# Will this change to a Trainium2 kernel pass its check?

The kernel runs 3 model parts in a row (gemma1b, dsv2, olmo1) on the 8 cores of one Trainium2 chip. It is written with Tile and Bass and kept as a source tree under src/, which a build step joins into one file. The check builds it, runs it in the instruction-level simulator with the race detector on, and compares the outputs with a reference. The source before the change passes.

## The change

~~~diff
--- a/src/common/stream.py
+++ b/src/common/stream.py
@@ -3,7 +3,7 @@
     def __init__(self, tc):
         self.tc, self.turn, self.flow = tc, 0, 0
         self.sems = [tc.alloc_semaphore(f"stream{i}") for i in range(self.DEPTH)]
-        self.flows = [tc.alloc_semaphore(f"flow{i}") for i in range(self.WINDOW)]
+        self.flows = [[tc.alloc_semaphore(f"flow{i}{s}") for s in range(self.WINDOW)] for i in range(2)]
         self.left, self.ticks, self.need = tc.alloc_semaphore("left"), 0, 0
     def sent(self, lanes):
         with lanes.section("sent", []) as s:
@@ -12,24 +12,39 @@
         self.ticks += 1
     def gate(self):
         self.need = self.ticks
-    def _issue(self, name, sem, queue, loads):
+    def batch(self, *loads, queue=None):
+        queue = queue or self.tc.nc.sync
+        sem = self.sems[self.turn % self.DEPTH]
+        loads = list(loads)
         tensors = list({id(load[0]): load[0] for load in loads}.values())
-        with self.tc.tile_critical(name=name, done={(sem, 16 * len(loads)): [t[:] for t in tensors]}):
+        with self.tc.tile_critical(name=f"load{self.turn}", done={(sem, 16 * len(loads)): [t[:] for t in tensors]}):
+            for tensor, source, *dst in loads:
+                queue.dma_start(dst[0] if dst else tensor[:], source).then_inc(sem, 16)
+        self.turn += 1
+    def run(self, *loads):
+        queue, counts, last, done = self.tc.nc.sync, [0] * self.WINDOW, {}, {}
+        sems = self.flows[self.flow % 2]
+        self.flow += 1
+        with self.tc.tile_critical(name=f"flow{self.flow}", done=done):
             if self.need:
                 queue.wait_ge(self.left, self.need)
                 self.need = 0
-            for tensor, source, *dst in loads:
-                queue.dma_start(dst[0] if dst else tensor[:], source).then_inc(sem, 16)
-    def batch(self, *loads, queue=None):
-        self._issue(f"load{self.turn}", self.sems[self.turn % self.DEPTH], queue or self.tc.nc.sync, list(loads))
-        self.turn += 1
-    def run(self, batches):
-        for loads in batches:
+            j = 0
             for tensor, source, *dst in loads:
                 dst = dst[0] if dst else tensor[:]
                 step = source.shape[1] if len(source.shape) < 3 else max(1, self.PIECE // (2 * source.shape[2]))
                 for at in range(0, source.shape[1], step):
-                    piece = slice(at, min(at + step, source.shape[1]))
-                    self._issue(f"flow{self.flow}", self.flows[self.flow % self.WINDOW], self.tc.nc.sync, [(tensor, source[:, piece], dst[:, piece])])
-                    self.flow += 1
+                    piece, s = slice(at, min(at + step, source.shape[1])), j % self.WINDOW
+                    if counts[s]:
+                        queue.wait_ge(sems[s], counts[s])
+                    queue.dma_start(dst[:, piece], source[:, piece]).then_inc(sems[s], 16)
+                    counts[s] += 16
+                    last[id(tensor)] = (tensor, {**last.get(id(tensor), (0, {}))[1], s: counts[s]})
+                    j += 1
+            for tensor, ends in last.values():
+                for s, count in ends.items():
+                    done.setdefault((sems[s], count), []).append(tensor[:])
+            for s, count in enumerate(counts):
+                if count:
+                    done.setdefault((sems[s], count), [])
 
--- a/src/schedule.py
+++ b/src/schedule.py
@@ -56,7 +56,8 @@
     for loads in ([norm], [wk0], [wk1], gains):
         stream.batch(*loads, queue=nc.scalar)
     rows = g_entry.own_rows(env.ins, g, pid), g_entry.query_rows(env.ins, g, pid)
-    stream.run(([rows[0]], setup.own_angles(env.ins, t, pid), [wv], [rows[1]], [wq], setup.query_angles(env.ins, env.c, t, pid)))
+    for loads in ([rows[0]], setup.own_angles(env.ins, t, pid), [wv], [rows[1]], [wq], setup.query_angles(env.ins, env.c, t, pid)):
+        stream.batch(*loads)
     setup.identity(nc, env.lanes, env.c, t)
     with Round(tc, [g.kvall[:], g.ysums0[:], g.ysums1[:], g.hall0[:], g.hall1[:], g.hallc[:]]) as r:
         g_entry.own(env, g, t)
@@ -66,12 +67,12 @@
         r.gather(0, g.kvo[:])
         stream.sent(env.lanes)
         stream.gate()
-        stream.run(([wo], *([load] for load in g_layer.lift_loads(env, g))))
+        stream.run(wo, *g_layer.lift_loads(env, g))
         setup.fill_queries(nc, env.lanes, env.arena, env.c, t)
         setup.mask(nc, env.lanes, env.c, t)
         g_queries.run(env, g)
         more, lowers = d_layer.attention_loads(env, d), g_layer.lower_loads(env, g)
-        stream.run(([more["w_kv"]], *lowers, [more["w_q"]]))
+        stream.run(more["w_kv"], *lowers[0], *lowers[1], more["w_q"])
         g_entry.residual(env, g)
         g_scores.run(env, g)
         setup.load_rest(nc, env.ins, env.c, t)
@@ -79,7 +80,7 @@
         r.scatter(1, g.yhead0[:])
         r.scatter(2, g.yhead1[:])
         d_ffn.prepare(env, d.gate0, d.gate1, d.up0, d.up1)
-        stream.run(([more["w_lift"]], [more["w_o"]], *([load] for load in d_layer.lift_loads(env, d))))
+        stream.run(more["w_lift"], more["w_o"], *d_layer.lift_loads(env, d))
         g_attn_out.run(env, g)
         r.gather(3, g.h20[:])
         r.gather(4, g.h21[:])
@@ -106,18 +107,18 @@
         nc.scalar.preload_act_table_set(GELU)
         g_ffn.lift_piece(env, g, 4, 7, banks=(3, 4, 6))
         d_ffn.prepare_lower(env, d)
-        stream.run(d_layer.lower_loads(env, d))
+        stream.run(*(load for half in d_layer.lower_loads(env, d) for load in half))
         nc.scalar.preload_act_table_set(LOG_EXP)
         d_queries.squares(env, d)
         d_queries.products(env, d, 0)
         d_queries.products(env, d, 1)
-        stream.run([load] for load in more["k"])
+        stream.run(*more["k"])
         d_queries.turn(env, d)
         d_keys.rotary(env, d)
         d_keys.run(env, d)
     env.nc.gpsimd.tensor_copy(env.c.y0t[:, :, :OWN], d.y0a[:])
     d_scores.run(env, d)
-    stream.run((more["qkv"][:1], more["qkv"][2:]))
+    stream.run(more["qkv"][0], more["qkv"][2])
 def dsv2_out(env, d, g, o):
     stream, more = env.stream, o_layer.loads(env, o)
     with Round(env.tc, [d.sumsx[:], d.sums0[:], d.sums1[:], d.hall2a[:], d.hall2b0[:], d.hall2b1[:], g.sumsb[:]]) as r:
@@ -127,13 +128,13 @@
         r.scatter(1, d.part0[:])
         d_mix.products(env, d, 1)
         r.scatter(2, d.part1[:])
-        stream.run((more["qkv"][1:2],))
+        stream.run(more["qkv"][1])
         g_ffn.lower_piece(env, g, 0, 4)
         d_attn_out.run(env, d, False)
         r.gather(3, d.h2a[:])
         g_ffn.lower_piece(env, g, 4, 9)
         r.scatter(6, g.partb[:])
-        stream.run((more["v"],))
+        stream.run(*more["v"])
         d_attn_out.run(env, d, True)
         r.gather(4, d.h2b0[:])
         r.gather(5, d.h2b1[:])
@@ -157,7 +158,7 @@
         g_output.own(env, g, y0)
         r.to_rank0(6, g.nat[:48, :], g_output.place(y0))
         d_ffn.lift_piece(env, d, 3, 6)
-        env.stream.run((o_layer.loads(env, o)["wo"],))
+        env.stream.run(*o_layer.loads(env, o)["wo"])
         nc.scalar.preload_act_table_set(LOG_EXP)
         d_fold.first(env, d)
         o_cache.run(env, o, 0)
~~~

## Review

The diff rewrites Stream.run in src/common/stream.py so that one critical section issues many DMA pieces over per-flow semaphores. What are DEPTH, WINDOW and PIECE, and how do the old _issue, sent and gate work?

~~~text
$ cat -n src/common/stream.py | sed -n '1,40p'
1	class Stream:
2	    DEPTH, WINDOW, PIECE = 8, 4, 2048
3	    def __init__(self, tc):
4	        self.tc, self.turn, self.flow = tc, 0, 0
5	        self.sems = [tc.alloc_semaphore(f"stream{i}") for i in range(self.DEPTH)]
6	        self.flows = [tc.alloc_semaphore(f"flow{i}") for i in range(self.WINDOW)]
7	        self.left, self.ticks, self.need = tc.alloc_semaphore("left"), 0, 0
8	    def sent(self, lanes):
9	        with lanes.section("sent", []) as s:
10	            s.pool.up(self.tc.nc.gpsimd.nop())
11	            self.tc.nc.gpsimd.nop().then_inc(self.left, 1)
12	        self.ticks += 1
13	    def gate(self):
14	        self.need = self.ticks
15	    def _issue(self, name, sem, queue, loads):
16	        tensors = list({id(load[0]): load[0] for load in loads}.values())
17	        with self.tc.tile_critical(name=name, done={(sem, 16 * len(loads)): [t[:] for t in tensors]}):
18	            if self.need:
19	                queue.wait_ge(self.left, self.need)
20	                self.need = 0
21	            for tensor, source, *dst in loads:
22	                queue.dma_start(dst[0] if dst else tensor[:], source).then_inc(sem, 16)
23	    def batch(self, *loads, queue=None):
24	        self._issue(f"load{self.turn}", self.sems[self.turn % self.DEPTH], queue or self.tc.nc.sync, list(loads))
25	        self.turn += 1
26	    def run(self, batches):
27	        for loads in batches:
28	            for tensor, source, *dst in loads:
29	                dst = dst[0] if dst else tensor[:]
30	                step = source.shape[1] if len(source.shape) < 3 else max(1, self.PIECE // (2 * source.shape[2]))
31	                for at in range(0, source.shape[1], step):
32	                    piece = slice(at, min(at + step, source.shape[1]))
33	                    self._issue(f"flow{self.flow}", self.flows[self.flow % self.WINDOW], self.tc.nc.sync, [(tensor, source[:, piece], dst[:, piece])])
34	                    self.flow += 1
~~~

DEPTH is 8, WINDOW 4, PIECE 2048; the old run opened one critical section per piece with done set before entry, while the new one fills done inside the block. Where is tile_critical defined?

~~~text
$ grep -rnE 'tile_critical|done_sem|critical_done|\bdone\b' lib/concourse
(library or docs, not printed)
~~~

The diff of src/schedule.py changes the calls of stream.run and stream.batch. Which loads, queues and sections surround the first hunks, and how many batches are issued?

~~~text
$ cat -n src/schedule.py | sed -n '28,96p'
28	import src.olmo1.plan as o_plan
29	import src.olmo1.scores as o_scores
30	import src.olmo1.token as o_token
31	from src.common import setup
32	from src.common.consts import GELU, LOG_EXP, SILU
33	from src.common.env import Env
34	from src.common.exchange import Round, on_rank0
35	from src.dsv2.config import FOLDED, OWN, SPLIT
36	def run(tc, ins, outs, stack):
37	    env = Env(tc, ins, stack)
38	    nc = env.nc
39	    g = env.arena.lay("gemma", g_plan.TABLE)
40	    d = env.arena.lay("dsv2", d_plan.TABLE)
41	    o = env.arena.lay("olmo", o_plan.TABLE)
42	    t = setup.place(nc, env.arena)
43	    with tc.manual_schedule():
44	        gemma_attention(env, g, d, t)
45	        gemma_ffn(env, g, d)
46	        dsv2_attention(env, d, g, o)
47	        dsv2_out(env, d, g, o)
48	        dsv2_ffn(env, d, g, o)
49	        tail(env, g, d, o, outs)
50	def gemma_attention(env, g, d, t):
51	    nc, tc, stream = env.nc, env.tc, env.stream
52	    wk0, wk1, wq, wv, wo = g_layer.attention_loads(env, g)
53	    nc.scalar.preload_act_table_set(LOG_EXP)
54	    pid = nc.sync.partition_id()
55	    norm, *gains = setup.first_gains(env.ins, t)
56	    for loads in ([norm], [wk0], [wk1], gains):
57	        stream.batch(*loads, queue=nc.scalar)
58	    rows = g_entry.own_rows(env.ins, g, pid), g_entry.query_rows(env.ins, g, pid)
59	    stream.run(([rows[0]], setup.own_angles(env.ins, t, pid), [wv], [rows[1]], [wq], setup.query_angles(env.ins, env.c, t, pid)))
60	    setup.identity(nc, env.lanes, env.c, t)
61	    with Round(tc, [g.kvall[:], g.ysums0[:], g.ysums1[:], g.hall0[:], g.hall1[:], g.hallc[:]]) as r:
62	        g_entry.own(env, g, t)
63	        setup.fill_gains(nc, env.lanes, env.arena, env.c, t)
64	        setup.fill_own(nc, env.lanes, env.arena, env.c, t)
65	        g_keys.run(env, g, t)
66	        r.gather(0, g.kvo[:])
67	        stream.sent(env.lanes)
68	        stream.gate()
69	        stream.run(([wo], *([load] for load in g_layer.lift_loads(env, g))))
70	        setup.fill_queries(nc, env.lanes, env.arena, env.c, t)
71	        setup.mask(nc, env.lanes, env.c, t)
72	        g_queries.run(env, g)
73	        more, lowers = d_layer.attention_loads(env, d), g_layer.lower_loads(env, g)
74	        stream.run(([more["w_kv"]], *lowers, [more["w_q"]]))
75	        g_entry.residual(env, g)
76	        g_scores.run(env, g)
77	        setup.load_rest(nc, env.ins, env.c, t)
78	        g_mix.run(env, g)
79	        r.scatter(1, g.yhead0[:])
80	        r.scatter(2, g.yhead1[:])
81	        d_ffn.prepare(env, d.gate0, d.gate1, d.up0, d.up1)
82	        stream.run(([more["w_lift"]], [more["w_o"]], *([load] for load in d_layer.lift_loads(env, d))))
83	        g_attn_out.run(env, g)
84	        r.gather(3, g.h20[:])
85	        r.gather(4, g.h21[:])
86	        r.gather(5, g.h2c[:])
87	        setup.fill_rest(nc, env.lanes, env.arena, env.c, t)
88	def gemma_ffn(env, g, d):
89	    d_keys.prepare(env, d)
90	    keys = d_layer.fold_kv(env, d, lambda i: range(3 * i - 12, 3 * i - 9) if i >= 4 else ())
91	    queries = d_layer.fold_q(env, d, lambda i: (i - 2,) if 2 <= i < 8 else range(6, 9) if i == 8 else ())
92	    g_ffn.first(env, g, keys, queries)
93	def dsv2_attention(env, d, g, o):
94	    nc, tc, stream = env.nc, env.tc, env.stream
95	    more = o_layer.loads(env, o)
96	    with Round(tc, [g.sumsa0[:], g.sumsa1[:], d.yall0[:], d.yall1[:], d.latall[:]]) as r:
~~~

The listing of src/schedule.py showed four batches on the scalar queue before six more that the change would issue as batches; that is ten over DEPTH 8. The grep placed tile_critical at lib/concourse/tile_rust.pyi line 849. What does it say about done?

~~~text
$ cat -n lib/concourse/tile_rust.pyi | sed -n '845,922p'
(library or docs, not printed)
~~~

The diff passes loads from other modules to run and batch, and run slices each source and destination. Which functions in src return loads, and which files define or call the stream?

~~~text
$ grep -rnE 'def [a-z_]*(loads|rows|angles|gains)\b|stream\.|_loads\(|tile_critical' src
src/olmo1/layer.py:2:def loads(env, m):
src/gemma1b/output.py:5:def rows(env, m):
src/gemma1b/layer.py:2:def rows(env, name):
src/gemma1b/layer.py:4:def attention_loads(env, m):
src/gemma1b/layer.py:8:def lift_loads(env, m):
src/gemma1b/layer.py:11:def lower_loads(env, m):
src/gemma1b/entry.py:6:def own_rows(ins, m, pid):
src/gemma1b/entry.py:8:def query_rows(ins, m, pid):
src/schedule.py:52:    wk0, wk1, wq, wv, wo = g_layer.attention_loads(env, g)
src/schedule.py:57:        stream.batch(*loads, queue=nc.scalar)
src/schedule.py:59:    stream.run(([rows[0]], setup.own_angles(env.ins, t, pid), [wv], [rows[1]], [wq], setup.query_angles(env.ins, env.c, t, pid)))
src/schedule.py:67:        stream.sent(env.lanes)
src/schedule.py:68:        stream.gate()
src/schedule.py:69:        stream.run(([wo], *([load] for load in g_layer.lift_loads(env, g))))
src/schedule.py:73:        more, lowers = d_layer.attention_loads(env, d), g_layer.lower_loads(env, g)
src/schedule.py:74:        stream.run(([more["w_kv"]], *lowers, [more["w_q"]]))
src/schedule.py:82:        stream.run(([more["w_lift"]], [more["w_o"]], *([load] for load in d_layer.lift_loads(env, d))))
src/schedule.py:109:        stream.run(d_layer.lower_loads(env, d))
src/schedule.py:114:        stream.run([load] for load in more["k"])
src/schedule.py:120:    stream.run((more["qkv"][:1], more["qkv"][2:]))
src/schedule.py:130:        stream.run((more["qkv"][1:2],))
src/schedule.py:136:        stream.run((more["v"],))
src/schedule.py:160:        env.stream.run((o_layer.loads(env, o)["wo"],))
src/common/stream.py:17:        with self.tc.tile_critical(name=name, done={(sem, 16 * len(loads)): [t[:] for t in tensors]}):
src/common/order.py:64:        self.ctx = self.tc.tile_critical(name=self.name, done=self.done)
src/common/setup.py:34:def first_gains(ins, t):
src/common/setup.py:39:def own_angles(ins, t, pid):
src/common/setup.py:43:def query_angles(ins, c, t, pid):
src/common/setup.py:60:def gains(nc, dve, c, got, first, last):
src/common/setup.py:64:def fill_gains(nc, lanes, arena, c, t):
src/common/leave.py:2:def rows(nc, s, banks, ident, src, tokens, tiles, out, first=()):
src/dsv2/output.py:5:def rows(env, m, half, every, place):
src/dsv2/layer.py:3:def rows(env, name):
src/dsv2/layer.py:5:def attention_loads(env, m):
src/dsv2/layer.py:35:def lift_loads(env, m):
src/dsv2/layer.py:41:def lower_loads(env, m):
~~~

The stub lines 849-855 give just the signature of tile_critical, with done as a map; the src grep shows two places that open it, src/common/stream.py line 17 and src/common/order.py line 64. What do the docs pages say on done and on semaphores shared between critical sections?

~~~text
$ grep -rnE 'done=|done\b.*(semaphore|critical|count)|(clear|reset|reuse|count).*critical|critical.*(clear|reset|semaphore)' docs
(library or docs, not printed)
~~~

The grep listed src/dsv2/layer.py lines 3, 5, 35 and 41 as the makers of the dsv2 loads. What shapes do they have (a tuple of loads, or one load), which the new starred and nested calls depend on, and which tiles do they fill?

~~~text
$ cat -n src/dsv2/layer.py | sed -n '1,50p'
1	from src.common.consts import ACT, ALU, gain
2	from src.dsv2.config import GEMMA_TILES as G, TILES
3	def rows(env, name):
4	    return env.ins["dsv2_" + name].rearrange("(k p) n -> p k n", p=128)
5	def attention_loads(env, m):
6	    return {name: (w, rows(env, name)) for w, name in ((m.wkv, "w_kv"), (m.wq, "w_q"), (m.lift, "w_lift"), (m.wo, "w_o"))}
7	def _fold(nc, s, m, c, w, k, freed, parts):
8	    g = lambda k: gain(c, "dsv2_g_a")[:, k : k + 1]
9	    if k + G < TILES:
10	        term = m.wtmp[:, k % 2, : w.shape[2]]
11	        if k - 2 in freed:
12	            nc.scalar.wait_ge(s.dve.sem, freed[k - 2])
13	        nc.vector.wait_ge(s.act.sem, s.act.up(nc.scalar.activation(term, w[:, k + G, :], ACT.Copy, scale=g(k + G))))
14	    for to, columns in parts:
15	        if k + G < TILES:
16	            ins = nc.vector.scalar_tensor_tensor(to, columns(w[:, k, :]), g(k), columns(term), ALU.mult, ALU.add)
17	        else:
18	            ins = nc.vector.tensor_scalar(to, columns(w[:, k, :]), g(k), None, ALU.mult)
19	        freed[k] = s.dve.up(ins)
20	def fold_kv(env, m, tiles):
21	    freed = {}
22	    def work(s, i):
23	        for k in tiles(i):
24	            rotary = m.wkr[:, k, :].rearrange("p (r e) -> p r e", r=2), lambda ap: ap[:, 512:576].unsqueeze(1).to_broadcast([128, 2, 64])
25	            _fold(env.nc, s, m, env.c, m.wkv, k, freed, [(m.wkv[:, k, :512], lambda ap: ap[:, :512]), rotary])
26	    return (m.wkv, m.wkr, m.wtmp, env.c.gain), work
27	def fold_q(env, m, tiles):
28	    freed = {}
29	    heads = lambda ap: ap.rearrange("p (h e) -> p h e", h=2)
30	    def work(s, i):
31	        for k in tiles(i):
32	            rotary = heads(m.wqr[:, k, :]), lambda ap: heads(ap)[:, :, 128:192]
33	            _fold(env.nc, s, m, env.c, m.wq, k, freed, [(heads(m.wq[:, k, :])[:, :, :128], lambda ap: heads(ap)[:, :, :128]), rotary])
34	    return (m.wq, m.wqr, m.wtmp, env.c.gain), work
35	def lift_loads(env, m):
36	    out = []
37	    for name, tensors in (("w_gate", (m.gate0, m.gate1)), ("w_up", (m.up0, m.up1))):
38	        for i, t in enumerate(tensors):
39	            out.append((t, rows(env, name)[:, 8 * i : 8 * i + 8, :], t[:, : 8 * 684].rearrange("p (k n) -> p k n", k=8)))
40	    return out
41	def lower_loads(env, m):
42	    out = []
43	    for i, t in enumerate((m.down0, m.down1)):
44	        down = env.ins["dsv2_w_down"][:, 1024 * i : 1024 * i + 1024]
45	        out.append([(t, down[:640, :].rearrange("(k p) n -> p k n", p=128), t[:, :5, :]), (t, down[640:, :], t[:44, 5, :])])
46	    return out
~~~

Lines 4-46 of src/dsv2/layer.py showed single loads for attention_loads and lift_loads and a list of two loads per half for lower_loads, with a first w_down piece of 1024 columns. The docs grep pointed to 02-tile.md lines 118-160. How are several keys per tile, sharing, entry waits and in-section waits treated there?

~~~text
$ cat -n docs/trainium-docs/programming-models/02-tile.md | sed -n '116,172p'
(library or docs, not printed)
~~~

The src grep listed setup.first_gains at src/common/setup.py line 34, own_angles at 39 and query_angles at 43; the changed calls unpack own_angles and query_angles into batch. What tiles and source shapes do they load?

~~~text
$ cat -n src/common/setup.py | sed -n '1,80p'
1	import numpy as np
2	from concourse import bass, mybir
3	from src.common.arena import BF16, F32, WEIGHT, half
4	from src.common.consts import ALU, FAR, GAINS, LATER, ROWS
5	from src.common import tables
6	I32 = mybir.dt.int32
7	AT = WEIGHT + 138752
8	TEMPS = {
9	    "grow": (AT, [128, 128], BF16),
10	    "norm": (AT + 11520, [128, 9], BF16),
11	    "norm32": (AT + 11552, [128, 9], F32),
12	    "key1": (AT + 256, [128, 8, 48], I32),
13	    "diag": (AT + 1792, [128, 128], I32),
14	    "late": (AT + 8448, [128, 2, 384], BF16),
15	    "own": (AT + 3328, [128, 2, 128], BF16),
16	    "query": (AT + 7424, [128, 2, 2, 128], BF16),
17	    "turns": (AT + 3840, [128, 256], F32),
18	    "grow2": (AT + 4864, [128, 128], BF16),
19	    "key2": (AT + 5120, [128, 8, 32], I32),
20	    "cs2": (AT + 6144, [128, 2, 2, 32], BF16),
21	    "cs2r": (AT + 6400, [128, 2, 2, 4, 32], BF16),
22	}
23	def place(nc, arena):
24	    t = arena.lay("setup", TEMPS)
25	    t.tables = nc.inline_tensor(np.concatenate([tables.quarter_turn(32), tables.quarter_turn(64)], axis=1), "tables32")
26	    t.where = nc.inline_tensor(tables.positions(), "positions32")
27	    return t
28	def identity(nc, lanes, c, t):
29	    with lanes.section("setup.ident", [c.ident, c.ident32, t.diag, t.key1]) as s:
30	        nc.vector.wait_ge(s.pool.sem, s.pool.up(nc.gpsimd.iota(t.diag[:], [[1, 128]], base=0, channel_multiplier=-1)))
31	        s.dve.up(nc.vector.tensor_scalar(c.ident[:], t.diag[:], 0.0, None, ALU.is_equal))
32	        s.dve.up(nc.vector.tensor_scalar(c.ident32[:], t.diag[:], 0.0, None, ALU.is_equal))
33	        s.pool.up(nc.gpsimd.iota(t.key1[:], [[1, 8], [8, 48]], base=0, channel_multiplier=0))
34	def first_gains(ins, t):
35	    yield t.norm, ins["gemma1b_g_a"].rearrange("(p k) -> p k", k=9)
36	    for name, (first, rows, _, _) in GAINS.items():
37	        if 0 < first < LATER:
38	            yield t.grow, ins[name].rearrange("(r d) -> r d", d=128), t.grow[first - 9 : first - 9 + rows, :]
39	def own_angles(ins, t, pid):
40	    for i, name in enumerate(("cos", "sin")):
41	        mine = ins["gemma1b_" + name].rearrange("(j c) d -> c j d", c=8)[bass.ds(pid, 1), :, :]
42	        yield t.own, mine.rearrange("o j d -> (o j) d"), t.own[:48, i, :]
43	def query_angles(ins, c, t, pid):
44	    for i, name in enumerate(("cos", "sin")):
45	        tiles = ins["gemma1b_" + name].rearrange("(s k p) d -> s p k d", s=2, p=96)
46	        yield t.query, tiles[bass.ds(pid % 2, 1), :, :, :].rearrange("o p k d -> (o p) k d"), t.query[:96, i, :, :]
47	    yield c.pos, t.where[:, bass.ds(pid * 4 + 2, 4)], c.pos[:, 2:6]
48	def load_rest(nc, ins, c, t):
49	    nc.sync.dma_start(t.turns[:], t.tables[:, :])
50	    nc.sync.dma_start(c.pos[:, 0:2], t.where[:, 0:2])
51	    for name, (first, rows, _, _) in GAINS.items():
52	        if first >= LATER:
53	            at = first - LATER
54	            nc.sync.dma_start(t.grow2[at : at + rows, :], ins[name].rearrange("(r d) -> r d", d=128))
55	    for row, name in ((92 - LATER, "olmo1_cos"), (93 - LATER, "olmo1_sin")):
56	        twice = ins[name][:, :].unsqueeze(1).to_broadcast([1, 2, 64])
57	        nc.sync.dma_start(t.grow2[row : row + 1, :].rearrange("p (r d) -> p r d", r=2), twice)
58	    for i, name in enumerate(("cos", "sin")):
59	        nc.sync.dma_start(t.cs2[:, i, :, :], ins["dsv2_" + name].rearrange("(q p) d -> p q d", p=128))
60	def gains(nc, dve, c, got, first, last):
61	    for at, count, added, factor in [*GAINS.values(), (92, 2, 0.0, 1.0)]:
62	        if first <= at < last:
63	            dve.up(nc.vector.tensor_scalar(c.gain[:, at : at + count], got[:, at - first : at - first + count], added, factor, ALU.add, ALU.mult))
64	def fill_gains(nc, lanes, arena, c, t):
65	    b = arena.banks
66	    with lanes.section("setup.gains", [c.ident, c.gain, t.grow, b[0]]) as s:
67	        count = LATER - 9
68	        rows = s.pe.up(nc.tensor.transpose(half(b[0])[:, 0:count], t.grow[:count, :], c.ident[:count, :count]))
69	        nc.vector.wait_ge(s.pe.sem, rows)
70	        gains(nc, s.dve, c, half(b[0]), 9, LATER)
71	def fill_own(nc, lanes, arena, c, t):
72	    bank = arena.banks[2]
73	    with lanes.section("setup.own", [c.ident, c.cs1, t.own, bank]) as s:
74	        for i in range(2):
75	            last = nc.tensor.transpose(half(bank)[:, 48 * i : 48 * i + 48], t.own[:48, i, :], c.ident[:48, :48])
76	        nc.vector.wait_ge(s.pe.sem, s.pe.up(last))
77	        s.dve.up(nc.vector.tensor_copy(c.cs1[:].rearrange("p a t -> p (a t)"), half(bank)[:, :96]))
78	def fill_queries(nc, lanes, arena, c, t):
79	    bank = arena.banks[2]
80	    with lanes.section("setup.queries", [c.ident, c.csq, t.query, bank]) as s:
~~~

02-tile.md lines 139-161 showed that sections may share a semaphore, that the done map may grow in the body, and that Tile adds the entry count to the body's own wait_ge on a listed semaphore; setup.py lines 34-47 gave disjoint destination slices for t.own, t.query and c.pos. The src grep listed src/olmo1/layer.py line 2: are the entries k, qkv, v and wo lists of loads or single loads, and which tiles do they write?

~~~text
$ cat -n src/olmo1/layer.py | sed -n '1,40p'
1	from src.olmo1.config import CHUNK
2	def loads(env, m):
3	    rows = lambda name: env.ins["olmo1_" + name].rearrange("(k p) n -> p k n", p=128)
4	    cache = lambda name: env.ins["olmo1_" + name].rearrange("b h (s j) e -> (h s) b (j e)", j=2)
5	    wide = lambda t: t[:].rearrange("p (b x) e -> p b (x e)", x=2)
6	    k, wo = cache("k_past"), rows("w_o")
7	    return {
8	        "k": [(t, k[:, CHUNK // 2 * i : CHUNK // 2 * (i + 1), :], wide(t)) for i, t in enumerate((m.k0, m.k1, m.k2, m.k3))],
9	        "qkv": [(m.wq, rows("w_q")), (m.wk, rows("w_k")), (m.wv, rows("w_v"))],
10	        "v": [(m.v, cache("v_past"), wide(m.v))],
11	        "wo": [(m.wo0, wo[:, 0:8, :]), (m.wo1, wo[:, 8:16, :])],
12	    }
~~~

src/olmo1/layer.py lines 8-11 showed lists of loads for k, qkv, v and wo, so the new unpacking keeps every load. The src grep listed src/gemma1b/layer.py lines 4-11: does lower_loads return exactly two lists, as lowers[0] and lowers[1] in the diff assume, and what do wv, wq, wo and the lift loads fill?

~~~text
$ cat -n src/gemma1b/layer.py | sed -n '1,30p'
1	from src.gemma1b.config import EARLY, HIDDEN_TILES, LATE, SPLIT, WIDTH
2	def rows(env, name):
3	    return env.ins["gemma1b_" + name].rearrange("(k p) n -> p k n", p=128)
4	def attention_loads(env, m):
5	    runs = lambda name: env.ins["gemma1b_" + name].rearrange("(p k) n -> p k n", k=9)
6	    k = runs("w_k")
7	    return (m.wk0, k[:, :EARLY, :]), (m.wk1, k[:, EARLY:, :]), (m.wq, runs("w_q")), (m.wv, runs("w_v")), (m.wo, rows(env, "w_o"))
8	def lift_loads(env, m):
9	    up = rows(env, "w_up")
10	    return (m.gate, rows(env, "w_gate")), (m.up0, up[:, :LATE, :]), (m.up1, up[:, LATE:, :])
11	def lower_loads(env, m):
12	    full = len(HIDDEN_TILES) - 1
13	    tail = HIDDEN_TILES[-1][1]
14	    out = []
15	    for t, columns in ((m.down0, slice(0, 128 * SPLIT)), (m.down1, slice(128 * SPLIT, WIDTH))):
16	        down = env.ins["gemma1b_w_down"][:, columns]
17	        body = down[: 128 * full, :].rearrange("(k p) n -> p k n", p=128)
18	        out.append([(t, body, t[:, :full, :]), (t, down[128 * full :, :], t[:tail, full, :])])
19	    return out
~~~

src/gemma1b/layer.py lines 15-19 return exactly two lists, so lowers[0] and lowers[1] lose nothing. The doc says Tile orders aliased tensors at the edges of a section but not inside it. Do tiles that now share one flow section, such as wo with gate and up, wkv with down, and olmo wq with wv, lie on separate offsets in the plan tables?

~~~text
$ grep -rnE '^ +"(w[a-z0-9]+|gate[01]?|up[01]|down[01]|lift|k[0-3]|v)": \(|^(WEIGHT|EARLY|LATE|SPLIT|[A-Z_]+) = [A-Z0-9( ]+$|def lay|alloc_sbuf_tensor_at' src
src/olmo1/config.py:4:CHUNK = 24
src/olmo1/plan.py:4:    "v": (W + 46848, [128, 96, 128], BF16),
src/olmo1/plan.py:5:    "wq": (W + 96000, [128, 16, 256], BF16),
src/olmo1/plan.py:6:    "wk": (W + 104192, [128, 16, 256], BF16),
src/olmo1/plan.py:7:    "wv": (W + 138752, [128, 16, 256], BF16),
src/olmo1/plan.py:8:    "wo0": (W + 112384, [128, 8, 256], BF16),
src/olmo1/plan.py:9:    "wo1": (W + 146944, [128, 8, 256], BF16),
src/gemma1b/config.py:3:OWN = 48
src/gemma1b/config.py:4:SPLIT = 5
src/gemma1b/config.py:5:FIRST = 32
src/gemma1b/config.py:6:EARLY = 4
src/gemma1b/config.py:7:LATE = 4
src/gemma1b/config.py:8:HIDDEN = 864
src/gemma1b/config.py:10:TURN = 24
src/gemma1b/plan.py:3:    "wk0": (W, [128, 4, 256], BF16),
src/gemma1b/plan.py:4:    "wk1": (W + 2048, [128, 5, 256], BF16),
src/gemma1b/plan.py:5:    "wv": (W + 4608, [128, 9, 256], BF16),
src/gemma1b/plan.py:6:    "wq": (W + 9216, [128, 9, 256], BF16),
src/gemma1b/plan.py:7:    "wo": (W + 13824, [128, 2, 1152], BF16),
src/gemma1b/plan.py:8:    "gate": (W + 22272, [128, 9, 864], BF16),
src/gemma1b/plan.py:9:    "up0": (W + 37824, [128, 4, 864], BF16),
src/gemma1b/plan.py:10:    "up1": (W + 44736, [128, 5, 864], BF16),
src/gemma1b/plan.py:11:    "down0": (W + 53376, [128, 7, 640], BF16),
src/gemma1b/plan.py:12:    "down1": (W + 62336, [128, 7, 512], BF16),
src/gemma1b/plan.py:28:    "v": (A + 43168, [128, 3, 256], BF16),
src/common/arena.py:12:    def lay(self, prefix, table):
src/common/arena.py:19:            out[name] = self.nc.alloc_sbuf_tensor_at(f"{prefix}_{name}", shape, dtype, offset=self.base + at)
src/common/consts.py:12:LATER = 40
src/common/consts.py:13:ROWS = 94
src/common/consts.py:28:    "weights2": (CONST + 7488, [128, 2], BF16),
src/dsv2/config.py:2:SPLIT = 8
src/dsv2/config.py:3:FOLDED = 5
src/dsv2/config.py:4:GEMMA_TILES = 9
src/dsv2/config.py:6:LATENT_TILES = 4
src/dsv2/config.py:9:FIRST = 6
src/dsv2/plan.py:3:    "wkv": (W + 69504, [128, 16, 576], BF16),
src/dsv2/plan.py:4:    "wq": (W + 87936, [128, 16, 384], BF16),
src/dsv2/plan.py:5:    "wqr": (W + 100224, [128, 9, 128], BF16),
src/dsv2/plan.py:6:    "lift": (W + 104128, [128, 4, 512], BF16),
src/dsv2/plan.py:7:    "wo": (W + 108224, [128, 2, 2048], BF16),
(49 lines in all)
~~~

The grep showed separate offsets for the pairs it printed: gemma wo ends at W+18432 before gate at W+22272, down1 ends at W+69504 where dsv2 wkv begins, and olmo wq ends at W+104192 before wv at W+138752. It did not print dsv2 gate and up or olmo k0-k3. Does the check agree that the changed kernel passes?

## Verdict

1. The change puts all pieces of a run in one critical section with four semaphores, alternating two sets; the six groups of entry loads become batches. Before, each piece had its own section, and Tile ordered increments on a shared semaphore.
2. Semaphore race inside a section: each piece waits for counts[s] before it increments sems[s] again, so at most one DMA per semaphore is in flight. Tile adds the entry count to that wait (02-tile.md line 157). Closed.
3. Reuse across sections: run n+2 takes the set of run n, and ten batches use eight stream semaphores. Tile makes an increment wait for the previous section's count (line 157). Closed.
4. Early read: last keeps each tile's final count on every semaphore used, and a tile under several keys needs all of them. The done map may grow in the body (line 147). Closed.
5. Lost load: gemma lower_loads returns two lists, and the dsv2 and olmo entries unpack completely. Closed.
6. Overlap inside one body: gemma wo, gate, up0, up1, then down0, down1, wkv, wq, and olmo wq, wv have disjoint offsets. dsv2 gate and up and olmo k0-k3 were not printed; open, likely disjoint.
7. Deadlock: the sync queue keeps its order, and body waits are for earlier pieces; the left wait stays first after gate. Whether traced consumers elsewhere block it was not read; open, unlikely.
8. The semaphore rule weighs most and holds: passes.

Forecast: passes.

## The check

~~~text
tile_stack_gemma1b_dsv2_olmo1.py: 48 modules, 1969 lines
Relative error of output 0 in the simulator: 5.159e-03
Relative error of output 1 in the simulator: 6.776e-03
Relative error of output 2 in the simulator: 7.658e-03
1 passed
~~~

## What the pass rests on

The check passed with 1 passed and relative errors up to 7.658e-03, so the forecast answer held, though a pass does not show why. Does the wait before each reuse of a semaphore inside a flow section carry that result? This patch removes that wait alone, on the lines of src/common/stream.py given in the diff.

In Stream.run the sync queue waits for counts[s] before it starts another piece on sems[s]. That wait keeps one DMA per semaphore in flight, so an intermediate value such as the one that ends wo, listed before gate and up in the same section, stands for known pieces. Without it, a later piece's increments can reach the value while an earlier piece is still in flight. The race detector should then report a semaphore race where a reader of wo, or of another tile that is not last, waits for its listed count.

~~~diff
--- a/src/common/stream.py
+++ b/src/common/stream.py
@@ -35,8 +35,6 @@
                 step = source.shape[1] if len(source.shape) < 3 else max(1, self.PIECE // (2 * source.shape[2]))
                 for at in range(0, source.shape[1], step):
                     piece, s = slice(at, min(at + step, source.shape[1])), j % self.WINDOW
-                    if counts[s]:
-                        queue.wait_ge(sems[s], counts[s])
                     queue.dma_start(dst[:, piece], source[:, piece]).then_inc(sems[s], 16)
                     counts[s] += 16
                     last[id(tensor)] = (tensor, {**last.get(id(tensor), (0, {}))[1], s: counts[s]})
~~~

The kernel should build, and the simulator should stop with a semaphore race on one of the flow semaphores, because increments of several pieces in flight can meet the wait for an intermediate count.

~~~text
tile_stack_gemma1b_dsv2_olmo1.py: 48 modules, 1967 lines
E   concourse.bass_interp.WorkerRaceCondition: Worker process crashed during simulation: 1 (exit code 1), 2 (exit code 1), 3 (exit code 1), 7 (exit code 1)
E   Worker 1 raised bass_rust.SemaphoreRace: PE (I-8966) waits for semaphore $125 flow00 >= 16, which can be met by SP (I-522) (incremented it to 16) and also by SP (I-526) (incremented it to 32): on hardware the wait may pass after either.
E   (The other workers' errors are in this exception's `raised`, and on stderr.)
1 failed
~~~

## Why

In Stream.run of src/common/stream.py, one flow section now issues its pieces on nc.sync over four semaphores, and a wait for counts[s] comes before each reuse of sems[s] in the body. The changed kernel passed with that wait. With the wait alone removed, worker 1 raised SemaphoreRace: PE waits for flow00 >= 16, which SP's I-522 (to 16) or I-526 (to 32) can meet. The message names no tile, and the runs do not isolate the two alternating semaphore sets, the ten batches on eight stream semaphores or the tile offsets. In these runs the check passed where each flow section either held a single piece, as before the change, or waited for a semaphore's earlier piece before reusing it; it failed where a section reused flow semaphores without that wait.

Read before the verdict: src/common/stream.py:1-40, src/schedule.py:28-96, lib/concourse/tile_rust.pyi:845-922, src/dsv2/layer.py:1-50, docs/trainium-docs/programming-models/02-tile.md:116-172, src/common/setup.py:1-80, src/olmo1/layer.py:1-40, src/gemma1b/layer.py:1-30.
